# Will this change to a Trainium2 kernel pass its check?

The kernel runs 4 model parts in a row (lintf, samvit, mingru, tinystar) on the 8 cores of one Trainium2 chip. It is written with Tile and Bass and kept as a source tree under src/, which a build step joins into one file. The check builds it, runs it in the instruction-level simulator with the race detector on, and compares the outputs with a reference. The source before the change passes.

## The change

~~~diff
--- a/src/mingru/gates.py
+++ b/src/mingru/gates.py
@@ -13,8 +13,8 @@
     th, feed, side, keep, shut, trail, zs = (k.t["min_" + n] for n in ("th", "feed", "side", "keep", "shut", "trail", "zs"))
     (f, mf), (u, mu), (y, my) = project(k, s)
     m = s.act.activation(th[:], f, ACT.Tanh, bias=k.t["min_halfb"][:], scale=0.5, after=[mf], last=[k.banks[plan.F]])
-    ms = s.pool.tensor_scalar(shut[:], th[:], -0.5, 0.5, OP.mult, OP.add, after=[m])
-    mk = s.dve.tensor_scalar(keep[:], th[:], 0.5, 0.5, OP.mult, OP.add, after=[m])
+    ms = s.dve.tensor_scalar(shut[:], th[:], -0.5, 0.5, OP.mult, OP.add, after=[m])
+    mk = s.dve.tensor_scalar(keep[:], th[:], 0.5, 0.5, OP.mult, OP.add)
     my = s.act.activation(side[:], y, ACT.Silu, after=[my], last=[k.banks[plan.Y]])
     mu = s.dve.scalar_tensor_tensor(feed[:], u, vectors.column(k, "mingru_b_u"), shut[:], OP.add, OP.mult, after=[mu, ms], last=[k.banks[plan.U]])
     m = s.dve.tensor_tensor_scan(trail[:], keep[:], feed[:], 0.0, OP.mult, OP.add, after=[mk, mu])
--- a/src/schedule.py
+++ b/src/schedule.py
@@ -39,9 +39,10 @@
         groups[16:16] = [tin_loads.past(ins, "k"), tin_loads.past(ins, "v")]
         take = Stream(k, groups, ORDER).take
         pid = setup.first(k, take)
-        take(3)
+        take(1)
         sam_bias.load(k, k.sp, pid)
         vectors.load(k, "samvit", k.sp)
+        take(1)
         setup.zeros(k)
         lintf(k, take)
         samvit(k, take)
@@ -51,7 +52,7 @@
     with section(k, "lin_in") as s:
         state.run(k, s, norm_in.run(k, s, norm_in.stats(k, s)))
     exchange.all_gather(k, "state", k.t["lin_parts"][:], k.t["lin_part"][:].rearrange(FLAT), "R p c -> S p R c")
-    take(6, "sent lin_part")
+    take(7, "sent lin_part")
     vectors.load(k, "mingru", k.sp)
     vectors.load(k, "tinystar", k.sp)
     with section(k, "lin_q") as s:
@@ -115,6 +116,8 @@
     exchange.all_gather(k, "normed", k.t["min_h"][:], k.t["min_sh"][:].rearrange(FLAT), "R p c -> S p R c")
     exchange.all_gather(k, "x", k.t["min_x"][:], k.t["sam_y"][:, 0:4, :].rearrange(FLAT), "R p c -> S p R c")
     take(1, "min_h")
+    with section(k, "tin_pair_keys") as s:
+        tin_keys.pair_keys(k, s)
     with section(k, "sam_rows") as s:
         rows.to_rows(k, s, k.t["sam_y"], k.t["sam_rows"][:], sam_plan.ROWS)
         s.holds(k.t["sam_y"], k.t["sam_rows"], k.t["ident"])
@@ -134,10 +137,10 @@
     with section(k, "tin_turn") as s:
         tin_keys.turn(k, s, range(6))
     outputs.store(k, "y1")
+    with section(k, "tin_pair_values") as s:
+        tin_keys.pair_values(k, s)
     with section(k, "min_attend") as s:
         min_second.attend(k, s)
-    with section(k, "tin_values") as s:
-        tin_keys.pair_values(k, s)
     with section(k, "min_mlp") as s:
         min_second.mlp(k, s)
     tables.use(k, "ln_exp")
--- a/src/tinystar/keys.py
+++ b/src/tinystar/keys.py
@@ -14,28 +14,33 @@
     for name in ("q", "kn", "vn"):
         s.pool.memset(k.t["tin_" + name][:], 0.0)
     s.holds(m, *(k.t["tin_" + n] for n in ("q", "kn", "vn")))
+def pair_up(k, s, name, slot):
+    main = k.w[name].rearrange("p (c a) (j e) -> p c a j e", a=2, e=64)
+    dst = slot[:, 0:3840].rearrange("p (c j a e) -> p c j a e", c=PAIRS, j=MAIN, a=2)
+    for a in range(2):
+        s.pool.tensor_copy(dst[:, :, :, a, :], main[:, :, a])
+    k.w[name + "2"], k.w[name + "2_tail"] = dst, slot[:, 3840:4608].rearrange("p (c e) -> p c e", c=PAIRS)
+    s.holds(slot, k.slot_of[name])
+    return k.w[name + "2_tail"]
+def pair_keys(k, s):
+    tail = pair_up(k, s, "tin_k", k.slot_of["lin_wo"])
+    for a in (0, 64):
+        s.pool.tensor_copy(tail[:, :, a : a + 64], k.w["tin_k_tail"])
 def turn(k, s, pairs):
-    main, tail, kt, tt = k.w["tin_k"].rearrange("p b (j e) -> p b j e", e=64), k.w["tin_k_tail"], k.t["tin_kt"], k.t["tin_tt"]
+    main, tail, kt, tt = k.w["tin_k2"], k.w["tin_k2_tail"], k.t["tin_kt"], k.t["tin_tt"]
     free = {}
     for c in pairs:
         b = plan.TURN[c % 2]
         ps = bank(k, b, [P, 6, P], BF)
-        tiles = [(ps[a * 64 : a * 64 + 64, j, :], main[:, 2 * c + a, j, :]) for a in range(2) for j in range(MAIN)]
-        tiles += [(ps[a * 64 : a * 64 + 64, MAIN, :], tail[:, c, :]) for a in range(2)]
+        tiles = [(ps[:, j, :], main[:, c, j].rearrange("p a e -> p (a e)")) for j in range(MAIN)] + [(ps[:, MAIN, :], tail[:, c, :])]
         m = mm.transposes(s.pe, tiles, k.t["ident"][:], after=free.get(b, ()))
         copy = (s.dve.tensor_copy, s.act.copy)[c % 2]
         copy(kt[:, c], ps[:, 0:MAIN], after=[m])
         free[b] = [copy(tt[:, c], ps[:, MAIN])]
-    s.holds(kt, tt, k.t["ident"], k.slot_of["tin_k"], *(k.banks[b] for b in plan.TURN))
+    s.holds(kt, tt, k.t["ident"], k.slot_of["lin_wo"], *(k.banks[b] for b in plan.TURN))
 def pair_values(k, s):
-    main, tail, slot = k.w["tin_v"].rearrange("p (c a) (j e) -> p c a j e", a=2, e=64), k.w["tin_v_tail"], k.slot_of["tin_k"]
-    v2 = slot[:, 0:3840].rearrange("p (c j a e) -> p c j a e", c=PAIRS, j=MAIN, a=2)
-    v2_tail = slot[:, 3840:4608].rearrange("p (c e) -> p c e", c=PAIRS)
-    z = s.pool.memset(v2_tail, 0.0)
-    for a in range(2):
-        s.dve.tensor_copy(v2[:, :, :, a, :], main[:, :, a])
+    tail = pair_up(k, s, "tin_v", k.slot_of["tin_k"])
+    s.pool.memset(tail, 0.0)
     for a in (0, 64):
-        s.act.copy(v2_tail[a : a + 64, :, a : a + 64], tail[a : a + 64], after=[z])
-    k.w["tin_v2"], k.w["tin_v2_tail"] = v2, v2_tail
-    s.holds(slot, k.slot_of["tin_v"])
+        s.pool.tensor_copy(tail[a : a + 64, :, a : a + 64], k.w["tin_v_tail"][a : a + 64])
 
~~~

## Review

The diff moves take counts in src/schedule.py, adds a pair_keys section, and moves pair_values ahead of min_attend. Which takes, sections and loads surround those hunks, in what order, and which arguments does Stream receive there?

~~~text
$ cat -n src/schedule.py | sed -n '1,80p'
1	from contextlib import ExitStack
2	from src import outputs, setup
3	from src.common import arena, consts, exchange, mm, rows, tables, vectors
4	from src.common.kit import Kit
5	from src.common.section import section
6	from src.common.stream import Stream
7	from src.lintf import loads as lin_loads
8	from src.lintf import mix, norm_in, query, state
9	from src.lintf import plan as lin_plan
10	from src.lintf import second as lin_second
11	from src.mingru import gates, own, stats
12	from src.mingru import loads as min_loads
13	from src.mingru import plan as min_plan
14	from src.mingru import second as min_second
15	from src.samvit import attention as sam_attention
16	from src.samvit import bias as sam_bias
17	from src.samvit import loads as sam_loads
18	from src.samvit import plan as sam_plan
19	from src.samvit import project_in
20	from src.samvit import second as sam_second
21	from src.tinystar import attention as tin_attention
22	from src.tinystar import keys as tin_keys
23	from src.tinystar import loads as tin_loads
24	from src.tinystar import plan as tin_plan
25	from src.tinystar import queries
26	from src.tinystar import second as tin_second
27	SLOTS = 16
28	FLAT = "p a b -> p (a b)"
29	ORDER = [*range(16), 0, 6, 7, 8, 9, 10, 11, 12, 13, 1, 2]
30	PLANS = (consts.PLAN, vectors.PLAN, lin_plan.TENSORS, sam_plan.TENSORS, min_plan.TENSORS, tin_plan.TENSORS)
31	def run(tc, ins, outs):
32	    with ExitStack() as es:
33	        k = Kit(tc, ins, outs)
34	        es.enter_context(arena.placed(k, PLANS, SLOTS))
35	        k.gathers = outputs.gathers(k)
36	        es.enter_context(exchange.opened(k, k.gathers))
37	        es.enter_context(tc.manual_schedule())
38	        groups = [*lin_loads.loads(ins), *sam_loads.loads(ins), *min_loads.loads(ins), *tin_loads.loads(ins)]
39	        groups[16:16] = [tin_loads.past(ins, "k"), tin_loads.past(ins, "v")]
40	        take = Stream(k, groups, ORDER).take
41	        pid = setup.first(k, take)
42	        take(3)
43	        sam_bias.load(k, k.sp, pid)
44	        vectors.load(k, "samvit", k.sp)
45	        setup.zeros(k)
46	        lintf(k, take)
47	        samvit(k, take)
48	        mingru(k, take)
49	        tinystar(k, take)
50	def lintf(k, take):
51	    with section(k, "lin_in") as s:
52	        state.run(k, s, norm_in.run(k, s, norm_in.stats(k, s)))
53	    exchange.all_gather(k, "state", k.t["lin_parts"][:], k.t["lin_part"][:].rearrange(FLAT), "R p c -> S p R c")
54	    take(6, "sent lin_part")
55	    vectors.load(k, "mingru", k.sp)
56	    vectors.load(k, "tinystar", k.sp)
57	    with section(k, "lin_q") as s:
58	        query.run(k, s)
59	    with section(k, "cols_lintf") as s:
60	        vectors.columns(k, s, "lintf", 2)
61	    with section(k, "lin_attend1") as s:
62	        x2 = lin_second.output(k, s, 1, mix.mixed(k, s, 1, mix.state(k, s)))
63	        ready = lin_second.normed(k, s, 1, *x2)
64	        tables.use(k, "gelu")
65	        lin_second.down(k, s, 1, x2[0], lin_second.up(k, s, 1, ready))
66	    tables.use(k, "ln_exp")
67	    with section(k, "cols_samvit") as s:
68	        vectors.columns(k, s, "samvit", 3)
69	def lintf_first_half(k, part):
70	    if part == 0:
71	        with section(k, "lin_mixed0") as s:
72	            mix.mixed(k, s, 0)
73	    if part == 1:
74	        with section(k, "lin_norm0") as s:
75	            lin_second.normed(k, s, 0, *lin_second.output(k, s, 0, None))
76	    if part == 2:
77	        with section(k, "lin_up0") as s:
78	            lin_second.up(k, s, 0)
79	    if part == 3:
80	        with section(k, "lin_down0") as s:
~~~

Those lines showed 16 slots, ORDER with 27 entries, past k and v inserted at group index 16, and take(3), take(6) ahead of lin_q. Continuing from the later hunks of src/schedule.py: which takes and sections lie between pair_keys, turn, pair_values and the tinystar part?

~~~text
$ cat -n src/schedule.py | sed -n '80,159p'
80	        with section(k, "lin_down0") as s:
81	            rows.to_rows(k, s, k.t["lin_y0"], k.t["lin_rows0"][:], lin_plan.REST[0]["rows"], [lin_second.down(k, s, 0)])
82	            s.holds(k.t["lin_rows0"])
83	def samvit(k, take):
84	    with section(k, "sam_kv") as s:
85	        project_in.keys_values(k, s)
86	    exchange.pair_swap(k, "kv", [(k.t["sam_k"][:, 1], k.t["sam_k"][:, 0]), (k.t["sam_v"][64:128, :], k.t["sam_v"][0:64, :])])
87	    take(4)
88	    with section(k, "sam_q") as s:
89	        project_in.queries(k, s)
90	        rows.to_rows(k, s, k.t["lin_y1"], k.t["lin_rows1"][:], lin_plan.REST[1]["rows"])
91	        s.holds(k.t["lin_rows1"], k.t["lin_y1"])
92	    outputs.send(k, "y0", 1)
93	    lintf_first_half(k, 0)
94	    with section(k, "sam_attention") as s:
95	        sam_second.attend(k, s, sam_attention.run(k, s))
96	    exchange.pair_swap(k, "hidden_in", [(k.t["sam_hh"][:, 1], k.t["sam_hh"][:, 0])])
97	    take(6)
98	    lintf_first_half(k, 1)
99	    with section(k, "idle") as s:
100	        mm.idle(k, s, 7, sam_plan.UP[0])
101	    tables.use(k, "gelu")
102	    with section(k, "sam_mlp") as s:
103	        sam_second.mlp(k, s)
104	    exchange.pair_swap(k, "sums", [(k.t["sam_recv"][:], k.t["sam_send"][:])])
105	    lintf_first_half(k, 2)
106	    tables.use(k, "ln_exp")
107	    with section(k, "min_cols") as s:
108	        vectors.columns(k, s, "mingru", 0)
109	    with section(k, "min_gain") as s:
110	        stats.fold_gain(k, s)
111	def mingru(k, take):
112	    with section(k, "sam_finish") as s:
113	        stats.normed(k, s, sam_second.finish(k, s, 4))
114	    tables.use(k, "silu")
115	    exchange.all_gather(k, "normed", k.t["min_h"][:], k.t["min_sh"][:].rearrange(FLAT), "R p c -> S p R c")
116	    exchange.all_gather(k, "x", k.t["min_x"][:], k.t["sam_y"][:, 0:4, :].rearrange(FLAT), "R p c -> S p R c")
117	    take(1, "min_h")
118	    with section(k, "sam_rows") as s:
119	        rows.to_rows(k, s, k.t["sam_y"], k.t["sam_rows"][:], sam_plan.ROWS)
120	        s.holds(k.t["sam_y"], k.t["sam_rows"], k.t["ident"])
121	    with section(k, "tin_cols") as s:
122	        vectors.columns(k, s, "tinystar", 1)
123	    lintf_first_half(k, 3)
124	    with section(k, "min_gates") as s:
125	        gates.run(k, s)
126	    tables.use(k, "ln_exp")
127	    exchange.all_to_all(k, "z", k.t["min_z"][:], k.t["min_zs"][:].rearrange(FLAT), "R p (S c) -> S p R c")
128	    take(6, "sent min_zs")
129	    with section(k, "min_own") as s:
130	        own.run(k, s)
131	    outputs.send(k, "y1")
132	    outputs.send(k, "y0", 0)
133	    outputs.store(k, "y0")
134	    with section(k, "tin_turn") as s:
135	        tin_keys.turn(k, s, range(6))
136	    outputs.store(k, "y1")
137	    with section(k, "min_attend") as s:
138	        min_second.attend(k, s)
139	    with section(k, "tin_values") as s:
140	        tin_keys.pair_values(k, s)
141	    with section(k, "min_mlp") as s:
142	        min_second.mlp(k, s)
143	    tables.use(k, "ln_exp")
144	def tinystar(k, take):
145	    with section(k, "tin_attention") as s:
146	        ready = queries.normed(k, s)
147	        q = queries.spread_heads(k, s, ready)
148	        mk, mv = queries.new_key_value(k, s)
149	        p = tin_attention.probabilities(k, s, tin_attention.maxima(k, s, q, mk))
150	        tin_second.attend(k, s, tin_attention.values(k, s, p, mv))
151	    tables.use(k, "gelu")
152	    exchange.all_gather(k, "step", k.t["tin_hh"][:], k.t["tin_hn"][:].rearrange(FLAT), "R p c -> S p R c")
153	    with section(k, "min_rows") as s:
154	        rows.to_rows(k, s, k.t["min_y"], k.t["min_rows"][:], min_plan.ROWS)
155	        s.holds(k.t["min_y"], k.t["min_rows"], k.t["ident"])
156	    outputs.send(k, "y2")
157	    with section(k, "tin_mlp") as s:
158	        tin_second.mlp(k, s)
159	    exchange.all_to_all(k, "step_sums", k.t["tin_parts"][:], k.t["tin_part"][:].rearrange(FLAT), "R p (S c) -> S p R c")
~~~

Both hunks are placed: pair_keys follows take(1, min_h) and pair_values now precedes min_attend, with the six-load take after z. From the Stream import of src/schedule.py: which lines elsewhere use slot_of or the named slots?

~~~text
$ grep -rnE 'slot_of|class Stream|Stream\(|slots|def take|take\(|def holds|def after_|\.last_use|sent ' src
src/tinystar/queries.py:24:    s.holds(h, qs, q, k.t["swap"], k.t["ident"], k.t["vec_tinystar"], k.slot_of["tin_wq"], k.banks[plan.SWAP])
src/tinystar/queries.py:34:    s.holds(kn, vn, k.slot_of["tin_wkk"])
src/tinystar/attention.py:68:    s.holds(vn, rinv, mix, tmp, p, k.t["ones"], k.t["swap"], k.slot_of["tin_k"], *(k.banks[b] for b in (plan.MIX, plan.ACROSS)))
src/tinystar/keys.py:29:    s.holds(kt, tt, k.t["ident"], k.slot_of["tin_k"], *(k.banks[b] for b in plan.TURN))
src/tinystar/keys.py:31:    main, tail, slot = k.w["tin_v"].rearrange("p (c a) (j e) -> p c a j e", a=2, e=64), k.w["tin_v_tail"], k.slot_of["tin_k"]
src/tinystar/keys.py:40:    s.holds(slot, k.slot_of["tin_v"])
src/tinystar/second.py:13:    s.holds(y, mix, x2, x2b, hn, *(k.t["tin_" + n] for n in ("sq", "c", "t", "rstd")), k.slot_of["tin_wo"])
src/tinystar/second.py:24:    s.holds(k.t["tin_hh"], hid, part, k.t["ident"], k.t["vec_tinystar"], k.slot_of["tin_up0"])
src/samvit/project_in.py:20:    s.holds(*(k.t[n] for n in ("ident", "ones", EPS, "vec_samvit", "cols_samvit")), k.slot_of["sam_wk"], k.slot_of["sam_wv"])
src/samvit/project_in.py:27:    s.holds(h, q, k.t["ident"], k.t["vec_samvit"], k.slot_of["sam_wq"], k.banks[plan.Q])
src/samvit/second.py:13:    s.holds(y, mix, x2, x2b, hh, *(k.t["sam_" + n] for n in ("sq", "c", "t", "rstd")), k.slot_of["sam_wo"])
src/samvit/second.py:25:        sent = s.act.copy(send[:, at, :], out[:, :, N : 2 * N], after=[m], last=[send] if g else ())
src/samvit/second.py:27:    s.holds(hh, hid, x2, own, k.t["ident"], k.t["vec_samvit"], *(k.slot_of[n] for n in ("sam_up0", "sam_up1", "sam_down0", "sam_down1")))
src/schedule.py:40:        take = Stream(k, groups, ORDER).take
src/schedule.py:42:        take(3)
src/schedule.py:54:    take(6, "sent lin_part")
src/schedule.py:87:    take(4)
src/schedule.py:97:    take(6)
src/schedule.py:117:    take(1, "min_h")
src/schedule.py:128:    take(6, "sent min_zs")
src/common/section.py:29:    def holds(self, *tensors):
src/common/kit.py:13:        self.t, self.banks, self.w, self.slot_of = {}, [], {}, {}
src/common/arena.py:11:def layout(plans, slots):
src/common/arena.py:25:    base, total = {}, slots * SLOT * 2
src/common/arena.py:30:def placed(k, plans, slots):
src/common/arena.py:32:    spots, total = layout(plans, slots)
src/common/arena.py:38:        k.slots = [nc.alloc_sbuf_tensor_at(f"slot{i}", [P, SLOT], BF, offset=base + i * SLOT * 2) for i in range(slots)]
src/common/stream.py:21:class Stream:
src/common/stream.py:27:        slot, at, n, done = k.slots[i], 0, 0, {}
src/common/stream.py:30:                nop = queue.clobber_nop if name.startswith("sent ") else queue.keepalive_nop
src/common/stream.py:31:                nop([queue.lower_ap(k.t[name.removeprefix("sent ")][:])])
src/common/stream.py:38:                k.w[name], k.slot_of[name] = view, slot
src/common/stream.py:41:            done[(sem, n)] = [slot[:], *(k.t[name.removeprefix("sent ")][:] for name in behind)]
src/common/stream.py:43:    def take(self, n, *behind, queue=None):
src/setup.py:13:    take(1, queue=k.act)
src/mingru/gates.py:11:    s.holds(h, k.slot_of["min_w3"])
src/mingru/stats.py:11:    s.holds(k.slot_of["min_w3"], k.t["min_halfb"], k.t["cols_mingru"])
src/mingru/second.py:14:    s.holds(z, own, x2, x2b, *(k.t["min_" + n] for n in ("sq", "t", "rstd", "hm")), k.slot_of["min_wo"])
src/mingru/second.py:28:    s.holds(h, act, hid, x2, y, *(k.slot_of[f"min_{n}"] for n in ("gate0", "gate1", "gate2", "down0", "down1")))
src/lintf/query.py:16:    s.holds(h, q, k.t["lin_min"], k.t["vec_lintf"], k.t["ident"], k.slot_of["lin_wq"], k.banks[plan.Q])
(44 lines in all)
~~~

The schedule imports Stream from src.common.stream, with 16 slots and a 27-entry ORDER. What does Stream do per take: which slot, which queue, which wait before the slot is overwritten, and where are k.w and k.slot_of set?

~~~text
$ cat -n src/common/stream.py | sed -n '1,60p'
1	from math import prod
2	from src.common.arena import SLOT
3	from src.common.kit import P
4	RUN = 512
5	SEMS = 8
6	PATTERNS = {1: ("p (a) -> p a",), 2: ("p (a b) -> p a b",), 3: ("p (a b c) -> p a b c",)}
7	def whole(src, *shape):
8	    return [(lambda v: v, src)], shape
9	def strips(src, *shape):
10	    n = shape[-1]
11	    return [(lambda v, c=c: v[:, :, c : min(c + RUN, n)], src[:, :, c : min(c + RUN, n)]) for c in range(0, n, RUN)], shape
12	def cols(w, lo=0, hi=None):
13	    hi = w.shape[1] if hi is None else hi
14	    return strips(w[:, lo:hi].rearrange("(k p) n -> p k n", p=P), w.shape[0] // P, hi - lo)
15	def rows(w, lo, hi):
16	    return strips(w[lo * P : hi * P, :].rearrange("(k p) n -> p k n", p=P), hi - lo, w.shape[1])
17	def side_by_side(*ws):
18	    kk, n = ws[0].shape
19	    pieces = [(lambda v, i=i: v[:, :, i, :], w[:, :].rearrange("(k p) n -> p k n", p=P)) for i, w in enumerate(ws)]
20	    return pieces, (kk // P, len(ws), n)
21	class Stream:
22	    def __init__(self, k, groups, order):
23	        self.k, self.groups, self.order, self.next = k, list(groups), order, 0
24	        self.sems = [k.tc.alloc_semaphore(f"load{i}") for i in range(SEMS)]
25	    def load(self, queue, behind=()):
26	        k, i, group, sem = self.k, self.order[self.next], self.groups[self.next], self.sems[self.next % SEMS]
27	        slot, at, n, done = k.slots[i], 0, 0, {}
28	        with k.tc.tile_critical(name=f"load{self.next}", done=done):
29	            for name in behind:
30	                nop = queue.clobber_nop if name.startswith("sent ") else queue.keepalive_nop
31	                nop([queue.lower_ap(k.t[name.removeprefix("sent ")][:])])
32	            for name, (pieces, shape) in group:
33	                size = prod(shape)
34	                view = slot[:, at : at + size].rearrange(*PATTERNS[len(shape)], **dict(zip("abc", shape)))
35	                for select, src in pieces:
36	                    queue.dma_start(out=select(view), in_=src).then_inc(sem, 16)
37	                    n += 16
38	                k.w[name], k.slot_of[name] = view, slot
39	                at += size
40	            assert at <= SLOT, group
41	            done[(sem, n)] = [slot[:], *(k.t[name.removeprefix("sent ")][:] for name in behind)]
42	        self.next += 1
43	    def take(self, n, *behind, queue=None):
44	        for i in range(n):
45	            self.load(queue or self.k.sp, () if i else behind)
~~~

Stream shows load k uses slot ORDER[k], semaphore k modulo 8, and puts the group views in k.w; takes still total 27, but load 3 now issues after the state gather. Hazards: load 3, slots lin_wo and tin_k. From the tin_loads import: which weights make up each tinystar group?

~~~text
$ grep -rnE '\("(lin|sam|min|tin)_[a-z0-9_]+",|\(f"(lin|sam|min|tin)_|def (loads|past)|return|for .* in|whole|strips|side_by_side|cols\(|rows\(' src/tinystar/loads.py
1:from src.common.stream import cols, rows, side_by_side, whole
3:    main = whole(past[:, 0, 0:640, :].rearrange("b (p j) e -> p b (j e)", j=5), 12, 320)
5:    return main, ([(lambda v, a=a: v[a * 64 : a * 64 + 64], tail[a]) for a in range(2)], (6, 64))
6:def past(ins, c):
8:    return [(f"tin_{c}", main), (f"tin_{c}_tail", tail)]
9:def loads(ins):
10:    yield [("tin_wq", cols(ins["tinystar_w_q"]))]
11:    yield [("tin_wkk", side_by_side(ins["tinystar_w_k"], ins["tinystar_w_k"])), ("tin_wv", cols(ins["tinystar_w_v"]))]
12:    yield [("tin_wo", cols(ins["tinystar_w_o"]))]
13:    yield [("tin_up0", cols(ins["tinystar_w_up"])), ("tin_down0", rows(ins["tinystar_w_down"], 0, 3))]
~~~

The Stream lines do not list the groups; the slot that lin_wo fills decides sharing. From lin_loads, sam_loads and min_loads in src/schedule.py: what groups do these three build, and which lines read k.w entries?

~~~text
$ grep -rnE 'k\.w\[|"lin_w|\(f?"(lin|sam|min)_[a-z]+[0-9{]*.*(cols|rows|whole|strips|side_by_side)' src
src/tinystar/queries.py:13:    w = mm.column_blocks([k.w["tin_wq"]], KT)
src/tinystar/queries.py:27:    h, kn, vn, wkk, wv = (*(k.t["tin_" + n] for n in ("h", "kn", "vn")), k.w["tin_wkk"], k.w["tin_wv"])
src/tinystar/attention.py:49:    main, tail = k.w["tin_v2"], k.w["tin_v2_tail"]
src/tinystar/keys.py:18:    main, tail, kt, tt = k.w["tin_k"].rearrange("p b (j e) -> p b j e", e=64), k.w["tin_k_tail"], k.t["tin_kt"], k.t["tin_tt"]
src/tinystar/keys.py:31:    main, tail, slot = k.w["tin_v"].rearrange("p (c a) (j e) -> p c a j e", a=2, e=64), k.w["tin_v_tail"], k.slot_of["tin_k"]
src/tinystar/keys.py:39:    k.w["tin_v2"], k.w["tin_v2_tail"] = v2, v2_tail
src/tinystar/second.py:9:    w = mm.column_blocks([k.w["tin_wo"]], KT)
src/tinystar/second.py:17:    up, down = mm.column_blocks([k.w["tin_up0"]], HT), mm.row_blocks([k.w["tin_down0"]], HT)
src/samvit/project_in.py:9:    k_all, v_all, wv = k.t["sam_k"], k.t["sam_v"], k.w["sam_wv"]
src/samvit/project_in.py:10:    out, m = project.project(k, s, plan.K, mm.column_blocks([k.w["sam_wk"]], KT), lambda kt: h[:, kt, :], KT, KT, N, "samvit_b_k", ready=lambda kt: [ready[kt]])
src/samvit/project_in.py:24:    out, m = project.project(k, s, plan.Q, mm.column_blocks([k.w["sam_wq"]], KT), lambda kt: h[:, kt, :], KT, KT, N, "samvit_b_q")
src/samvit/loads.py:4:        yield [("sam_w" + w, cols(ins["samvit_w_" + w]))]
src/samvit/loads.py:5:    yield [("sam_wo", cols(ins["samvit_w_o"]))]
src/samvit/loads.py:7:        yield [(f"sam_up{i}", cols(ins["samvit_w_up"], i * 768, i * 768 + 768))]
src/samvit/loads.py:9:        yield [(f"sam_down{i}", rows(ins["samvit_w_down"], i * 6, i * 6 + 6))]
src/samvit/second.py:9:    w = mm.column_blocks([k.w["sam_wo"]], KT)
src/samvit/second.py:18:    up = mm.column_blocks([k.w["sam_up0"], k.w["sam_up1"]], 6)
src/samvit/second.py:19:    down = mm.row_blocks([k.w["sam_down0"], k.w["sam_down1"]], 6)
src/common/stream.py:38:                k.w[name], k.slot_of[name] = view, slot
src/mingru/gates.py:7:    h, w = k.t["min_h"], k.w["min_w3"]
src/mingru/stats.py:7:    w = k.w["min_w3"]
src/mingru/loads.py:3:    yield [("min_w3", side_by_side(*(ins["mingru_w_" + c] for c in "yuf")))]
src/mingru/loads.py:4:    yield [("min_wo", rows(ins["mingru_w_o"], 0, 8))]
src/mingru/loads.py:7:        yield [(f"min_gate{i}", cols(ins["mingru_w_mgate"], *at)), (f"min_up{i}", cols(ins["mingru_w_mup"], *at))]
src/mingru/loads.py:8:    yield [("min_down0", rows(ins["mingru_w_mdown"], 0, 8))]
src/mingru/loads.py:9:    yield [("min_down1", rows(ins["mingru_w_mdown"], 8, 12))]
src/mingru/second.py:9:    w = lambda kt, m: k.w["min_wo"][:, kt, m * P : (m + 1) * P]
src/mingru/second.py:20:        w = mm.column_blocks([k.w[f"min_{name}{i}"] for i in range(3)], KT)
src/mingru/second.py:25:    w = mm.row_blocks([k.w["min_down0"], k.w["min_down1"]], 8)
src/lintf/query.py:8:    h, wq, q = k.t["lin_h"], k.w["lin_wq"], k.t["lin_q"]
src/lintf/query.py:16:    s.holds(h, q, k.t["lin_min"], k.t["vec_lintf"], k.t["ident"], k.slot_of["lin_wq"], k.banks[plan.Q])
src/lintf/state.py:17:    kp, mms = by_rows(k, plan.K, k.w["lin_wk"], "lintf_b_k")
src/lintf/state.py:19:    vp, mms = by_rows(k, plan.V, k.w["lin_wv"], "lintf_b_v")
src/lintf/state.py:32:    s.holds(k.t["lin_h"], kk, v, part, tmp, k.t["vec_first"], k.t["ident"], k.slot_of["lin_wk"], *(k.banks[b] for b in (plan.K, plan.V, *plan.STATE)))
src/lintf/loads.py:3:    yield [("lin_wk", cols(ins["lintf_w_k"])), ("lin_wv", cols(ins["lintf_w_v"]))]
src/lintf/loads.py:4:    yield [("lin_wq", cols(ins["lintf_w_q"])), ("lin_wo", cols(ins["lintf_w_o"]))]
src/lintf/loads.py:6:        yield [(f"lin_up{i}", cols(ins["lintf_w_mup"], i * 1024, i * 1024 + 1024))]
src/lintf/loads.py:8:        yield [(f"lin_down{i}", rows(ins["lintf_w_mdown"], i * 8, i * 8 + 8))]
src/lintf/second.py:9:    w = mm.column_blocks([k.w["lin_wo"]], KT)
src/lintf/second.py:13:    s.holds(x, mix, x2, x2b, k.t["ident"], k.t["vec_lintf"], k.slot_of["lin_wo"])
(42 lines in all)
~~~

ORDER with the group lists suggests load 25 (tin_wo) lands in slot 1, where load 1 put lin_wq and lin_wo, and the take of six precedes tin_turn. From the section import of src/schedule.py: how do holds, after and engine order become waits around tin_pair_keys and tin_turn?

~~~text
$ cat -n src/common/section.py | sed -n '1,80p'
1	from contextlib import contextmanager
2	NAMES = ("pe", "act", "dve", "pool")
3	class Lane:
4	    def __init__(self, name, engine, sem, done):
5	        self.engine, self.sem, self.done, self.n, self.passed = engine, sem, done, 0, {}
6	        self.serial = name == "pool"
7	    def wait(self, *marks):
8	        for lane, n in filter(None, marks):
9	            if self.passed.get(id(lane), 0) < n:
10	                self.engine.wait_ge(lane.sem, n)
11	                self.passed[id(lane)] = n
12	    def count(self, inst, last=()):
13	        inst.then_inc(self.sem, 1)
14	        self.n += 1
15	        if last:
16	            self.done.setdefault((self.sem, self.n), []).extend(t[:] for t in last)
17	        return self, self.n
18	    def __getattr__(self, name):
19	        call = getattr(self.engine, name)
20	        def counted(*args, after=(), last=(), **kw):
21	            self.wait(*after, (self, self.n) if self.serial else None)
22	            return self.count(call(*args, **kw), last)
23	        return counted
24	class Section:
25	    def __init__(self, k):
26	        self.done, self.held = {}, []
27	        self.lanes = [Lane(n, getattr(k, n), k.sems[n], self.done) for n in NAMES]
28	        self.pe, self.act, self.dve, self.pool = self.lanes
29	    def holds(self, *tensors):
30	        self.held += [t[:] for t in tensors]
31	    def close(self):
32	        for lane in self.lanes:
33	            if lane.n:
34	                self.done.setdefault((lane.sem, lane.n), []).extend(self.held)
35	@contextmanager
36	def section(k, name):
37	    s = Section(k)
38	    with k.tc.tile_critical(name=name, done=s.done):
39	        yield s
40	        s.close()
~~~

The group count in slot arithmetic depends on loops that were not yet printed. From the group lines of lin_loads, sam_loads and min_loads: how many up, down, w and gate groups does each loop yield?

~~~text
$ grep -rnE 'for .* in |yield' src
src/outputs.py:6:    return {name: k.nc.dram_tensor(f"{name}_all", list(shape), BF) for name, shape in SHAPES.items()}
src/outputs.py:9:        return [(lambda r, h=h: h * 512 + r * 64, k.t[f"lin_rows{h}"][:]) for h in (0, 1)]
src/tinystar/queries.py:9:    s.holds(k.t["min_y"], k.t["tin_h"], *(k.t["tin_a_" + n] for n in ("sq", "c", "t", "rstd")), k.t["ones"], k.t[EPS], k.t["cols_tinystar"])
src/tinystar/queries.py:19:    for src, m, swapped, copy in ((qs[:], mq, 0, s.dve.tensor_copy), (sw, ms, 1, s.act.copy)):
src/tinystar/queries.py:20:        for a in range(2):
src/tinystar/queries.py:27:    h, kn, vn, wkk, wv = (*(k.t["tin_" + n] for n in ("h", "kn", "vn")), k.w["tin_wkk"], k.w["tin_wv"])
src/tinystar/queries.py:29:    m = mm.chain(s.pe, [vectors.bias_mm(k, kp, "tinystar_b_kk", 0, N)] + [(kp, wkk[:, kt].rearrange("p a n -> p (a n)"), h[:, kt, :]) for kt in range(KT)])
src/tinystar/queries.py:32:    m = mm.chain(s.pe, [vectors.bias_row_mm(k, vp, "tinystar_b_vv", 0, N)] + [(vp, h[:, kt, :], twice(wv[:, kt, :])) for kt in range(KT)])
src/tinystar/attention.py:8:    kt, tt, q, kn, mask = (k.t["tin_" + n] for n in ("kt", "tt", "q", "kn", "masks"))
src/tinystar/attention.py:13:        for i in range(2):
src/tinystar/attention.py:16:    for j in range(3 * g, min(3 * g + 3, MAIN)):
src/tinystar/attention.py:17:        mms += [(out[:, j % 3, c * 24 : c * 24 + 24], kt[:, c, j, :], qc(c)) for c in range(PAIRS)]
src/tinystar/attention.py:19:        mms += [(out[:, 2, c * 24 : c * 24 + 24], tt[:, c, :], qc(c)) for c in range(PAIRS)] + [(out[:, 2, :], k.t["ident"][:], mask[:, 0, :])]
src/tinystar/attention.py:24:    m1, m2, m3, mx, d = (k.t["tin_" + n] for n in ("m1", "m2", "m3", "m", "d"))
src/tinystar/attention.py:33:    m = mm.transposes(s.pe, ((tp[:, i, :], m3[:, i * 72 : i * 72 + 72]) for i in range(2)), k.t["ident"][:], after=[m])
src/tinystar/attention.py:41:    for g, n in enumerate(TILES):
src/tinystar/attention.py:45:    s.holds(p, *(k.t["tin_" + n] for n in ("kt", "tt", "q", "kn", "masks")), *(k.banks[b] for b in plan.S))
src/tinystar/attention.py:48:    p, vn, rinv, mix, tmp = (k.t["tin_" + n] for n in ("p", "vn", "rinv", "mix", "tmp"))
src/tinystar/attention.py:52:    mms = [(out[:, cols(c)], main[:, c, j].rearrange("p a e -> p (a e)"), p[:, j, cols(c)], [ready[j]]) for j in range(MAIN) for c in range(PAIRS)]
src/tinystar/attention.py:53:    mms += [(out[:, cols(c)], tail[:, c, :], p[:, 5, cols(c)], [ready[5]]) for c in range(PAIRS)]
src/tinystar/attention.py:54:    md = mm.chain(s.pe, ((den, k.t["ones"][:], p[:, j, :], [ready[j]]) for j in range(7)))
src/tinystar/attention.py:60:    for a in range(2):
src/tinystar/attention.py:64:    for a in range(2):
src/tinystar/attention.py:68:    s.holds(vn, rinv, mix, tmp, p, k.t["ones"], k.t["swap"], k.slot_of["tin_k"], *(k.banks[b] for b in (plan.MIX, plan.ACROSS)))
src/tinystar/loads.py:5:    return main, ([(lambda v, a=a: v[a * 64 : a * 64 + 64], tail[a]) for a in range(2)], (6, 64))
src/tinystar/loads.py:10:    yield [("tin_wq", cols(ins["tinystar_w_q"]))]
src/tinystar/loads.py:11:    yield [("tin_wkk", side_by_side(ins["tinystar_w_k"], ins["tinystar_w_k"])), ("tin_wv", cols(ins["tinystar_w_v"]))]
src/tinystar/loads.py:12:    yield [("tin_wo", cols(ins["tinystar_w_o"]))]
src/tinystar/loads.py:13:    yield [("tin_up0", cols(ins["tinystar_w_up"])), ("tin_down0", rows(ins["tinystar_w_down"], 0, 3))]
src/tinystar/keys.py:14:    for name in ("q", "kn", "vn"):
src/tinystar/keys.py:16:    s.holds(m, *(k.t["tin_" + n] for n in ("q", "kn", "vn")))
src/tinystar/keys.py:20:    for c in pairs:
src/tinystar/keys.py:23:        tiles = [(ps[a * 64 : a * 64 + 64, j, :], main[:, 2 * c + a, j, :]) for a in range(2) for j in range(MAIN)]
src/tinystar/keys.py:24:        tiles += [(ps[a * 64 : a * 64 + 64, MAIN, :], tail[:, c, :]) for a in range(2)]
src/tinystar/keys.py:29:    s.holds(kt, tt, k.t["ident"], k.slot_of["tin_k"], *(k.banks[b] for b in plan.TURN))
src/tinystar/keys.py:35:    for a in range(2):
src/tinystar/keys.py:37:    for a in (0, 64):
src/tinystar/second.py:7:    y, mix, x2, x2b, hn = k.t["min_y"], *(k.t["tin_" + n] for n in ("mix", "x2", "x2b", "hn"))
src/tinystar/second.py:13:    s.holds(y, mix, x2, x2b, hn, *(k.t["tin_" + n] for n in ("sq", "c", "t", "rstd")), k.slot_of["tin_wo"])
src/tinystar/second.py:14:    s.holds(*(k.t[n] for n in ("ident", "ones", EPS, "vec_tinystar", "cols_tinystar")))
(219 lines in all)
~~~

Section lines show close attaching held tensors to each used lane and the pool lane waiting for its previous count; the printed listing stopped before the loads of lintf, samvit and mingru. From those yields: which ranges set the group count, and how large is SLOT?

~~~text
$ grep -rnE '^    for (w|i|i, at|at|i, \(.*\)) in |^def loads|SLOT =|^    yield|^        yield' src
src/tinystar/loads.py:9:def loads(ins):
src/tinystar/loads.py:10:    yield [("tin_wq", cols(ins["tinystar_w_q"]))]
src/tinystar/loads.py:11:    yield [("tin_wkk", side_by_side(ins["tinystar_w_k"], ins["tinystar_w_k"])), ("tin_wv", cols(ins["tinystar_w_v"]))]
src/tinystar/loads.py:12:    yield [("tin_wo", cols(ins["tinystar_w_o"]))]
src/tinystar/loads.py:13:    yield [("tin_up0", cols(ins["tinystar_w_up"])), ("tin_down0", rows(ins["tinystar_w_down"], 0, 3))]
src/samvit/attention.py:15:    for i in range(PER):
src/samvit/loads.py:2:def loads(ins):
src/samvit/loads.py:3:    for w in "kvq":
src/samvit/loads.py:4:        yield [("sam_w" + w, cols(ins["samvit_w_" + w]))]
src/samvit/loads.py:5:    yield [("sam_wo", cols(ins["samvit_w_o"]))]
src/samvit/loads.py:6:    for i in range(2):
src/samvit/loads.py:7:        yield [(f"sam_up{i}", cols(ins["samvit_w_up"], i * 768, i * 768 + 768))]
src/samvit/loads.py:8:    for i in range(2):
src/samvit/loads.py:9:        yield [(f"sam_down{i}", rows(ins["samvit_w_down"], i * 6, i * 6 + 6))]
src/common/mm.py:4:    for i, (out, lhsT, rhs, *marks) in enumerate(mms):
src/common/mm.py:12:    for i in range(n):
src/common/section.py:39:        yield s
src/common/arena.py:5:SLOT = 4608
src/common/arena.py:40:        yield
src/common/exchange.py:24:        yield
src/mingru/gates.py:10:        yield out, mm.chain(s.pe, [(out, w[:, kt, i, :], h[:, 0:FROM, kt * 64 : kt * 64 + 64]) for kt in range(KT)])
src/mingru/loads.py:2:def loads(ins):
src/mingru/loads.py:3:    yield [("min_w3", side_by_side(*(ins["mingru_w_" + c] for c in "yuf")))]
src/mingru/loads.py:4:    yield [("min_wo", rows(ins["mingru_w_o"], 0, 8))]
src/mingru/loads.py:5:    for i in range(3):
src/mingru/loads.py:7:        yield [(f"min_gate{i}", cols(ins["mingru_w_mgate"], *at)), (f"min_up{i}", cols(ins["mingru_w_mup"], *at))]
src/mingru/loads.py:8:    yield [("min_down0", rows(ins["mingru_w_mdown"], 0, 8))]
src/mingru/loads.py:9:    yield [("min_down1", rows(ins["mingru_w_mdown"], 8, 12))]
src/lintf/loads.py:2:def loads(ins):
src/lintf/loads.py:3:    yield [("lin_wk", cols(ins["lintf_w_k"])), ("lin_wv", cols(ins["lintf_w_v"]))]
src/lintf/loads.py:4:    yield [("lin_wq", cols(ins["lintf_w_q"])), ("lin_wo", cols(ins["lintf_w_o"]))]
src/lintf/loads.py:5:    for i in range(2):
src/lintf/loads.py:6:        yield [(f"lin_up{i}", cols(ins["lintf_w_mup"], i * 1024, i * 1024 + 1024))]
src/lintf/loads.py:7:    for i in range(2):
src/lintf/loads.py:8:        yield [(f"lin_down{i}", rows(ins["lintf_w_mdown"], i * 8, i * 8 + 8))]
~~~

Counts are settled: 6 lintf, 8 samvit, 7 mingru, 2 past and 4 tinystar groups; load 25 is tin_wo, ORDER[25] is 1, and it falls in the take of six. From tile_critical in section.py: does the library derive critical-block waits from instruction reads and writes plus done?

~~~text
$ grep -rnE 'tile_critical|done\b.*(sem|critical)|semaphore.*critical|critical.*(clear|reset|read|writ|wait)' lib/concourse
(library or docs, not printed)
~~~

The grep answers only where it stands: lib/concourse/tile_rust.pyi, line 849, declares tile_critical; it did not say how waits are derived. From that line: what waits precede a critical block, and what does done cover for bytes touched by more than one block?

~~~text
$ cat -n lib/concourse/tile_rust.pyi | sed -n '849,928p'
(library or docs, not printed)
~~~

The stub gave the tile_critical signature with done as a map from semaphore and count to access patterns; it did not show how waits are derived. From that parameter: does any page of docs state what a later block waits for when it touches tensors named in done?

~~~text
$ grep -rnE 'done=|`done`|tile_critical.*(done|wait|order|body|depend)|critical.*(reads|writes|later|earlier)' docs
(library or docs, not printed)
~~~

The docs lines say that with done Tile shares the ordering, listed tensors finish when every key naming them is reached, and counts start at section entry; full entry-wait rules stayed unread. Slot 1 is the deciding hazard: paired keys written, tin_wo loaded over them, then transposed. Does the check report wrong outputs from that overwrite?

## Verdict

1. The change copies the paired keys into slot_of["lin_wo"] in tin_pair_keys, and turn reads them there. Before, turn read tin_k in its own load slot.
2. Groups: lintf 6 (0-5), samvit 8 (6-13), min_w3 14, min_wo 15, past k 16, past v 17, then five mingru groups 18-22, tin_wq 23, tin_wkk 24, tin_wo 25, tin_up0 26. stream.py:26-27 gives load n slot ORDER[n]. ORDER[1] = 1 holds lin_wq and lin_wo; ORDER[25] = 1 receives tin_wo.
3. New takes 1+1+1+7+4+6 = 20, then 1, so take(6, "sent min_zs") issues loads 21-26. It stands after tin_pair_keys and before tin_turn. SLOT is 4608 and the paired keys occupy 0:4608, so tin_wo overwrites keys.
4. Section and load both name slot 1 in done, so Tile likely orders pair_keys, load 25, turn. That is no race or cycle, but turn transposes tin_wo as keys. The slot stays one tensor and written, so no bad read.
5. Gates: ms waits for m on DVE; mk follows on the same engine; feed waits for ms. This point is closed. Pool copies in pair_up and the tail are serial (section.py:6, 21).
6. pair_values overwrites slot 0 after pair_keys read it; turn no longer reads it. This point is closed.
7. Load 3 (lin_up1) moves behind lin_part; lin_attend1 follows. Semaphore 3 with load 11 stays open, low weight; entry-wait rules were not read.
Attention scores become wrong.

Forecast: wrong values.

## The check

~~~text
tile_stack_lintf_samvit_mingru_tinystar.py: 48 modules, 1436 lines
Relative error of output 0 in the simulator: 2.576e-03
Relative error of output 1 in the simulator: 3.557e-03
Relative error of output 2 in the simulator: 4.698e-03
Relative error of output 3 in the simulator: 1.054e-01
E   AssertionError: relative error 1.054258e-01 > 2e-2 in output 3
E   assert 0.10542576980055253 < 0.02
1 failed
~~~

## Finding the cause

In the run output 3 has relative error 1.054e-01 while outputs 0 to 2 stay under 5e-03, consistent with tin_wo landing over the paired keys. ORDER names slots 3, 4 and 5 once. From schedule.py:78-81: which sections read and hold lin_up1, lin_down0 and lin_down1?

~~~text
$ cat -n src/lintf/second.py | sed -n '1,50p'
1	from src.common import gelu, mm, norm, project
2	from src.common.kit import OP, P
3	from src.lintf import plan
4	from src.lintf.config import EPS, HT, KT, N, WIDTH
5	def output(k, s, half, mixed):
6	    b = plan.REST[half]
7	    x, mix, x2, x2b = k.t["lin_x"], k.t["lin_mix"], k.t["lin_x2"], k.t["lin_x2b"]
8	    residual = lambda m: (x[:, m * P : (m + 1) * P], k.t["ident"][:, half * N : half * N + N])
9	    w = mm.column_blocks([k.w["lin_wo"]], KT)
10	    out, m = project.project(k, s, b["out"], w, lambda kt: mix[:, kt, :], KT, KT, N, "lintf_b_o", residual, ready=lambda kt: [mixed])
11	    mm.idle(k, s, half, b["norm"][0])
12	    xb, xf = project.split_sum(k, s, "lin", out, b["out"], [m])
13	    s.holds(x, mix, x2, x2b, k.t["ident"], k.t["vec_lintf"], k.slot_of["lin_wo"])
14	    return xf, xb
15	def normed(k, s, half, xf, xb):
16	    b, x2, x2b = plan.REST[half], k.t["lin_x2"], k.t["lin_x2b"]
17	    ready = norm.feature_norm(k, s, "lin", x2[:], x2b[:], k.t["lin_hn"], range(KT), WIDTH, EPS, "lintf_g_m", "lintf_b_m", b["norm"], (xf, xb), idle=(3 * half, 4 * half, b["up"][0]))
18	    s.holds(x2, x2b, *(k.t["lin_" + n] for n in ("sq", "c", "t", "rstd", "hn")), k.t["ones"], k.t[EPS], k.t["cols_lintf"])
19	    return ready
20	def up(k, s, half, ready=(None,) * KT):
21	    h, hid = k.t["lin_hn"], k.t["lin_hid"]
22	    w = mm.column_blocks([k.w["lin_up0"], k.w["lin_up1"]], 8)
23	    marks = gelu.up(k, s, lambda kt: h[:, kt, :], ready, w, KT, HT, N, "lintf_b_mup", plan.REST[half]["up"], hid)
24	    s.holds(h, hid, k.t["ident"], k.t["vec_lintf"], k.slot_of["lin_up0"], k.slot_of["lin_up1"])
25	    return marks
26	def down(k, s, half, xf=None, ready=(None,) * HT):
27	    b, hid, y = plan.REST[half]["down"], k.t["lin_hid"], k.t[f"lin_y{half}"]
28	    w = mm.row_blocks([k.w["lin_down0"], k.w["lin_down1"]], 8)
29	    (out,), (m,) = gelu.down(k, s, hid, ready, w, HT, KT, N, "lintf_b_mdown", [b])
30	    m = s.dve.tensor_tensor(y[:], out, k.t["lin_x2"][:], OP.add, after=[m, xf], last=[k.banks[b]])
31	    s.holds(hid, y, k.t["lin_x2"], k.t["ident"], k.t["vec_lintf"], k.slot_of["lin_down0"], k.slot_of["lin_down1"])
32	    return m
~~~

Other users of those slots stay open. From the group names in lintf/loads.py: does a line anywhere in src name lin_up or lin_down, apart from the load and the second half of lintf?

~~~text
$ grep -rnE 'lin_up|lin_down|lin_\{|k\.slots|slot_of\[f|slot_of\[n|slot_of\["lin_wo"\]|lin_second\.(up|down)' src
src/tinystar/keys.py:23:    s.holds(slot, k.slot_of[name])
src/tinystar/keys.py:26:    tail = pair_up(k, s, "tin_k", k.slot_of["lin_wo"])
src/tinystar/keys.py:40:    s.holds(kt, tt, k.t["ident"], k.slot_of["lin_wo"], *(k.banks[b] for b in plan.TURN))
src/samvit/second.py:27:    s.holds(hh, hid, x2, own, k.t["ident"], k.t["vec_samvit"], *(k.slot_of[n] for n in ("sam_up0", "sam_up1", "sam_down0", "sam_down1")))
src/schedule.py:66:        lin_second.down(k, s, 1, x2[0], lin_second.up(k, s, 1, ready))
src/schedule.py:78:        with section(k, "lin_up0") as s:
src/schedule.py:79:            lin_second.up(k, s, 0)
src/schedule.py:81:        with section(k, "lin_down0") as s:
src/schedule.py:82:            rows.to_rows(k, s, k.t["lin_y0"], k.t["lin_rows0"][:], lin_plan.REST[0]["rows"], [lin_second.down(k, s, 0)])
src/common/arena.py:38:        k.slots = [nc.alloc_sbuf_tensor_at(f"slot{i}", [P, SLOT], BF, offset=base + i * SLOT * 2) for i in range(slots)]
src/common/stream.py:27:        slot, at, n, done = k.slots[i], 0, 0, {}
src/common/stream.py:38:                k.w[name], k.slot_of[name] = view, slot
src/mingru/second.py:28:    s.holds(h, act, hid, x2, y, *(k.slot_of[f"min_{n}"] for n in ("gate0", "gate1", "gate2", "down0", "down1")))
src/lintf/loads.py:6:        yield [(f"lin_up{i}", cols(ins["lintf_w_mup"], i * 1024, i * 1024 + 1024))]
src/lintf/loads.py:8:        yield [(f"lin_down{i}", rows(ins["lintf_w_mdown"], i * 8, i * 8 + 8))]
src/lintf/second.py:13:    s.holds(x, mix, x2, x2b, k.t["ident"], k.t["vec_lintf"], k.slot_of["lin_wo"])
src/lintf/second.py:22:    w = mm.column_blocks([k.w["lin_up0"], k.w["lin_up1"]], 8)
src/lintf/second.py:24:    s.holds(h, hid, k.t["ident"], k.t["vec_lintf"], k.slot_of["lin_up0"], k.slot_of["lin_up1"])
src/lintf/second.py:28:    w = mm.row_blocks([k.w["lin_down0"], k.w["lin_down1"]], 8)
src/lintf/second.py:31:    s.holds(hid, y, k.t["lin_x2"], k.t["ident"], k.t["vec_lintf"], k.slot_of["lin_down0"], k.slot_of["lin_down1"])
~~~

One further point bears on slot reuse: arena.placed allocates the slots beside planned tensors. From the arena import of stream.py: can planned tensors lie over slot bytes, in particular over the slot of lin_up1?

~~~text
$ cat -n src/common/arena.py | sed -n '1,45p'
1	from contextlib import contextmanager
2	from src.common.kit import BF, F32, P
3	PRIVATE = ("const", "recv", "keys")
4	SHARED = ("even", "odd")
5	SLOT = 4608
6	def size_of(shape, dtype):
7	    n = 4 if dtype == F32 else 2
8	    for s in shape[1:]:
9	        n *= s
10	    return (n + 31) // 32 * 32
11	def layout(plans, slots):
12	    end = {r: 0 for r in PRIVATE + SHARED}
13	    spots = {}
14	    for plan in plans:
15	        at = {r: end[r] if r in PRIVATE else 0 for r in end}
16	        for region, name, shape, dtype, *over in plan:
17	            assert name not in spots, name
18	            if over:
19	                spots[name] = spots[over[0]]
20	                continue
21	            spots[name] = (region, at[region])
22	            at[region] += size_of(shape, dtype)
23	        for r in end:
24	            end[r] = max(end[r], at[r])
25	    base, total = {}, slots * SLOT * 2
26	    for r in PRIVATE + SHARED:
27	        base[r], total = total, total + end[r]
28	    return {name: base[region] + at for name, (region, at) in spots.items()}, total
29	@contextmanager
30	def placed(k, plans, slots):
31	    nc = k.nc
32	    spots, total = layout(plans, slots)
33	    with nc.sbuf_tensor("arena", [P, total // 2], BF) as arena:
34	        base = nc.lookup_mloc(arena).addr
35	        for plan in plans:
36	            for _, name, shape, dtype, *_ in plan:
37	                k.t[name] = nc.alloc_sbuf_tensor_at(name, list(shape), dtype, offset=base + spots[name])
38	        k.slots = [nc.alloc_sbuf_tensor_at(f"slot{i}", [P, SLOT], BF, offset=base + i * SLOT * 2) for i in range(slots)]
39	        k.banks = [nc.alloc_psum_tensor(f"bank{i}", [P, 512], F32) for i in range(8)]
40	        yield
41	def bank(k, i, shape, dtype=F32, base=0):
42	    n = 1
43	    for s in shape[1:]:
44	        n *= s
45	    ap = k.banks[i][:, :]
~~~

The lines answered: lin_second.up reads lin_up1, called at schedule.py:66 and lin_up0, part 2, both before tin_pair_keys; arena bases start after all slots, so planned tensors lie above them. ORDER has 3 once, at load 3. Does output 3 come within tolerance when paired keys lie there?

Output 3 has relative error 1.054e-01. The change made keys.py:26 write the paired keys into slot_of["lin_wo"], slot 1, in tin_pair_keys, and turn reads them there. ORDER[25] is 1, so load 25 (tin_wo, 4608 values per partition, the whole slot) fills the same bytes. After pair_keys the take(6, "sent min_zs") issues loads 21 to 26, before tin_turn. turn therefore transposes tin_wo as keys; outputs 0 to 2 do not depend on it. Slot 3 receives only load 3, lin_up1, because ORDER names 3 once; its reader lin_second.up runs at schedule.py:66 and in part 2 of lintf_first_half, both before tin_pair_keys. The paired keys therefore fit there until turn.

~~~diff
--- a/src/tinystar/keys.py
+++ b/src/tinystar/keys.py
@@ -23,7 +23,7 @@
     s.holds(slot, k.slot_of[name])
     return k.w[name + "2_tail"]
 def pair_keys(k, s):
-    tail = pair_up(k, s, "tin_k", k.slot_of["lin_wo"])
+    tail = pair_up(k, s, "tin_k", k.slot_of["lin_up1"])
     for a in (0, 64):
         s.pool.tensor_copy(tail[:, :, a : a + 64], k.w["tin_k_tail"])
 def turn(k, s, pairs):
@@ -37,7 +37,7 @@
         copy = (s.dve.tensor_copy, s.act.copy)[c % 2]
         copy(kt[:, c], ps[:, 0:MAIN], after=[m])
         free[b] = [copy(tt[:, c], ps[:, MAIN])]
-    s.holds(kt, tt, k.t["ident"], k.slot_of["lin_wo"], *(k.banks[b] for b in plan.TURN))
+    s.holds(kt, tt, k.t["ident"], k.slot_of["lin_up1"], *(k.banks[b] for b in plan.TURN))
 def pair_values(k, s):
     tail = pair_up(k, s, "tin_v", k.slot_of["tin_k"])
     s.pool.memset(tail, 0.0)
~~~

The check likely passes: output 3 falls below the 2e-2 limit, to a few 1e-3 like the other outputs, and outputs 0 to 2 stay at their present errors, because slot 3 receives no load after lin_up1 and its last weight reader precedes tin_pair_keys.

~~~text
tile_stack_lintf_samvit_mingru_tinystar.py: 48 modules, 1436 lines
Relative error of output 0 in the simulator: 2.576e-03
Relative error of output 1 in the simulator: 3.557e-03
Relative error of output 2 in the simulator: 4.698e-03
Relative error of output 3 in the simulator: 5.226e-03
1 passed
~~~

The fix was run again with one part left out at a time (lines of the changed kernel):
- src/tinystar/keys.py:26: needed; without it: E   concourse._compat.FailWithoutRetryException: tile_critical(done=...) section critical_2796_tin_turn (traced at src/common/section.py:38): no instruction of the body reads or writes timed_kernel/sl
- src/tinystar/keys.py:40: needed; without it: E   concourse._compat.FailWithoutRetryException: tile_critical(done=...) section critical_2796_tin_turn (traced at src/common/section.py:38): no instruction of the body reads or writes timed_kernel/sl

## Why

In src/tinystar/keys.py the change made pair_keys write the paired keys into slot_of["lin_wo"], which is slot 1. ORDER in src/schedule.py gives slot 1 to load 25 (tin_wo) as well, and take(6, "sent min_zs") issues that load after tin_pair_keys and before tin_turn, so turn transposed tin_wo as keys. The check reported a relative error of 1.054e-01 in output 3. Naming the slot of lin_up1 (slot 3, once in ORDER) instead, in pair_keys and in turn's holds, brought it to 5.226e-03 and the check passed. The runs isolate the choice of slot; that load 25 is the overwriter follows from the source, not from a message. In the source before the change and in the version that passed, no load entered the slot holding turn's keys between their writing and turn's reading; in the version that failed, one did.

Read before the verdict: src/schedule.py:1-80, src/schedule.py:80-159, src/common/stream.py:1-60, src/common/section.py:1-80, lib/concourse/tile_rust.pyi:849-928.
